# Will this change to a Trainium2 kernel pass its check?

The kernel runs 3 model parts in a row (pythia, gemma, granited) on the 8 cores of one Trainium2 chip. It is written with Tile and Bass and kept as a source tree under src/, which a build step joins into one file. The check builds it, runs it in the instruction-level simulator with the race detector on, and compares the outputs with a reference. The source before the change passes.

## The change

~~~diff
--- a/src/common/plan.py
+++ b/src/common/plan.py
@@ -29,15 +29,18 @@
         **stack(82944, mine=5632),
     },
     "granited": {
-        **stack(0, gu01=16384, xm=2048, q0=12288, act=6144, gu00=16384, small=2048, o0=8192, q1=8192, gain=2048),
-        **stack(73728, gu10=16384, gu11=16384, d00=8192, d01=8192, d10=8192, d11=8192, recv2=3968),
-        **stack(143232, k0=8192, v1=8192),
-        **stack(178176, recv=6144, const=18304, kv1=4096),
-        **stack(63488, rows=4096),
-        **stack(63488, v0=8192),
-        **stack(130656, kv0=4096),
-        **stack(156192, xt=1024),
+        **stack(116736, kv_raw=4096, kv=4096, s0=8192, small=2048),
+        **stack(143360, s1=8192, s2=8192),
+        **stack(18432, s3=8192, s4=8192),
+        **stack(55296, s5=8192, s6=8192),
+        **stack(36864, s7=8192, s8=8192),
+        **stack(73728, s9=8192),
+        **stack(92160, s10=8192, s11=8192, s12=8192),
+        **stack(135168, s13=8192),
+        **stack(0, act=6144, xm=2048, gain=2048, recv2=3968, xt=1024),
+        **stack(178176, recv=6144, const=18304),
         **stack(184320, gain_rows=4096),
+        **stack(82944, rows=4096),
     },
 }
 LIVE = (
@@ -48,12 +51,13 @@
     "pythia: y, gemma: w_qkv first xT0 xT1 wo wr w0 qkv mixT q low att xs",
     "gemma: wo wr w0 h2 mixT low x1T mlp tok first xs x1 w2",
     "gemma: hid3 hid0 hid2 hid1 wo wr w0 h2 w1 w2 low x1T mlp tok first xs x1, shared: shared",
-    "gemma: hid1 hid2 hid3 wo w0 down1 out mine tok first xs x1, granited: q0 k0 const",
-    "gemma: hid2 hid3 wo w0 down1 out mine tok first xs x1, granited: q0 k0 o0 v0 const",
-    "gemma: hid3 wo w0 down1 out mine tok first xs x1, granited: q0 k0 o0 v0 gu00 xt act small gain kv0 const recv",
-    "gemma: out mine tok first xs x1, granited: q0 k0 o0 v0 gu00 gu01 xm recv2 xt act small gain kv0 const recv",
-    "gemma: out, granited: gu01 xm q0 act gu00 small o0 q1 gain gu10 gu11 d00 d01 d10 d11 recv2 k0 v1 kv1 const recv,"
-    "shared: shared",
+    "gemma: hid0 hid1 hid2 hid3 wo w0 down1 out mine tok first xs x1, granited: kv_raw kv s0 small s1 s2 const recv",
+    "gemma: hid1 hid2 hid3 wo w0 down1 out mine tok first xs x1, granited: kv_raw kv s0 small s1 s2 s3 s4 const recv",
+    "gemma: hid2 hid3 wo w0 down1 out mine tok first xs x1, granited: kv_raw kv s0 small s1 s2 s3 s4 s5 s6 const recv",
+    "gemma: hid3 wo w0 down1 out mine tok first xs x1,"
+    "granited: kv_raw kv s0 small s1 s2 s3 s4 s5 s6 s7 s8 const recv",
+    "gemma: out mine tok first xs x1, granited: kv_raw kv s0 small s1 s2 s3 s4 s5 s6 s7 s8 s9 s10 s11 s12 s13 const"
+    " recv act xm gain recv2 xt, shared: shared",
 )
 BANKS = {
     "pythia": {
--- a/src/granited/keys.py
+++ b/src/granited/keys.py
@@ -24,7 +24,7 @@
     bank_pipeline(k.keys_relay, "key_blocks", steps, banks, [kc, ident])
 def join_kv(k, layer):
     wk, wv = of(k, layer, "wk", "wv")
-    t = k.map.turn("kv1" if layer else "kv0", "wkv", [128, KCH, 2 * E], n=1)
+    t = k.map.turn("kv", "wkv", [128, KCH, 2 * E], n=1)
     k.nc.scalar.copy(t[:, :, 0:E], wk[:])
     k.nc.gpsimd.tensor_copy(t[:, :, E:], wv[:])
     return t
--- a/src/granited/loads.py
+++ b/src/granited/loads.py
@@ -2,9 +2,11 @@
 from src.common.stream import Batches, Load, whole
 from src.granited.config import E, HID, KCH, LAYERS, OWN
 from src.granited.plan import place
-PLAN = (3, 2, 2, 2, 2, 1, 3, 2, 3, 1, 4, 1, 4, 1, 1, 1)
+PLAN = (4, 2, 2, 2, 3, 2, 2, 3, 2, 2, 2, 2, 2, 1, 1, 1)
 def tile(k, name, layer, shape):
-    out = k.streamed[name, layer] = place(k, name, layer, [128] + shape)
+    region = place(name, layer)
+    k.map.free(region)
+    out = k.streamed[name, layer] = k.map.tile(region, f"{name}_{layer}", [128] + shape)
     return out
 def of(k, layer, *names):
     return [k.streamed[name, layer] for name in names]
@@ -13,7 +15,9 @@
 def wq(k, l):
     return [whole(tile(k, "wq", l, [KCH, 256]), rows(k, "w_q", l))]
 def wkv(k, l):
-    return [whole(tile(k, name, l, [KCH, E]), rows(k, "w_" + name[1], l)) for name in ("wk", "wv")]
+    for name in ("wk", "wv"):
+        k.streamed[name, l] = k.map.turn("kv_raw", name, [128, KCH, E], n=1)
+    return [whole(k.streamed[name, l], rows(k, "w_" + name[1], l)) for name in ("wk", "wv")]
 def kc(k, l):
     src = k.ins["k_past"][l].rearrange("b o (q s) e -> (b o q) s e", q=4)
     out = tile(k, "kc", l, [64 * E])
--- a/src/granited/mlp.py
+++ b/src/granited/mlp.py
@@ -1,7 +1,7 @@
 from src.common.base import ACTF, ALU, BF16, F32
 from src.common.exchange import row_halves
 from src.common.matmul import blockwise
-from src.granited.attention import act, behind
+from src.granited.attention import act
 from src.granited.config import BATCH, KCH, LAYERS
 from src.granited.loads import of
 from src.granited.norm import gram, mean_square, rstd, scaled_input, small
@@ -40,7 +40,6 @@
     at = lambda rank, row: 32 * (rank % 4) + row // 4
     place = lambda rank, rows: hg[at(rank, rows.start) : at(rank, rows.stop), rank // 4, :]
     k.ex.all_gather(row_halves(place, send), hg, 32)
-    behind(k, l, "hid")
     return hg
 def down(k, l, hg):
     ps = k.bank("mm", [128, 2, BATCH])
--- a/src/granited/plan.py
+++ b/src/granited/plan.py
@@ -2,20 +2,14 @@
 from src.common.base import F32
 from src.common.layer import Layer
 from src.granited.config import BATCH, D, KCH, KT_PITCH, LAYERS, OWN
-PLACES = {
-    "kc": ("k0", "d10", "d00"), "wq": ("q0", "q1", "q0"), "wk": ("q0",) * 3, "wv": ("q0",) * 3,
-    "vc": ("v0", "v1", "v1"), "wo": ("o0", "d11", "d01"),
-    "wgu0": ("gu00", "gu10", "gu00"), "wgu1": ("gu00", "gu10", "gu00"),
-    "wgu2": ("gu01", "gu11", "gu01"), "wgu3": ("gu01", "gu11", "gu01"),
-    "wd0": ("d00", "k0", "d00"), "wd1": ("d01", "o0", "d01"),
-}
-SHARED = ("q0", "gu00", "gu01", "gu10", "gu11")
-def place(k, name, layer, shape):
-    region = PLACES[name][layer]
-    if region in SHARED:
-        return k.map.turn(region, name, shape, n=1)
-    k.map.free(region)
-    return k.map.tile(region, f"{name}_{layer}", shape)
+UNITS = ("kc", "wq", "vc", "wo", "wgu0", "wgu1", "wgu2", "wgu3", "wd0", "wd1")
+SLOTS = (
+    (0, 1, 2, 3, 4, 5, 6, 7, 8, 9),
+    (10, 11, 12, 13, 0, 1, 2, 3, 4, 5),
+    (6, 7, 8, 9, 10, 11, 12, 13, 0, 1),
+)
+def place(name, layer):
+    return f"s{SLOTS[layer][UNITS.index(name)]}"
 def begin(program, ins, out):
     k = Layer(program, Map(program.arena, "granited"), ins, out)
     m, c, k.streamed, k.behind_send = k.map, {}, {}, {}
--- a/src/schedule.py
+++ b/src/schedule.py
@@ -55,23 +55,25 @@
     k.loads, k.keys_relay = granited_loads.batches(k), Relay(k, "keys", ("pe", "dve", "act"))
     load_small(k)
     later_groups(g)
+    k.loads.advance()
     steps = prepare(k)
     tiles = down(g, steps)
     run(tiles, 1)
     k.loads.advance(g.last_part)
     run(tiles, 1)
     k.loads.advance(g.last_part)
+    store_tile(g, 0)
     run(tiles, 1)
     k.loads.advance(g.last_part)
+    store_tile(g, 1)
     run(tiles)
     run(steps)
     k.loads.advance(g.last_part)
     take_input(k, next_rows(g))
+    k.behind_send[0, "x"], k.behind_send[1, "mix"] = [lambda: store_tile(g, 2)], [lambda: store_tile(g, 3)]
     mix = first_attention(k, lambda: finish_last(g))
     behind_attention(k, 0, mix)
     g.ex_out.settle()
-    for what, some in (("mix", (0,)), ("x", (1, 2)), ("hid", (3,))):
-        k.behind_send[LAYERS - 1, what] = [lambda t=t: store_tile(g, t) for t in some]
     return k
 def schedule(program, ins, outs):
     p = pythia_stages(program, ins["pythia"], outs[0])
~~~

## Review

The diff moves kc, wq, vc, wo, wgu0 to wgu3, wd0 and wd1 into slots s0 to s13, changes PLAN to a new tuple, and moves the four store_tile calls in src/schedule.py. In which order do load_small, prepare, down, k.loads.advance, store_tile, first_attention and settle stand, and what calls begin for granited?

~~~text
$ cat -n src/schedule.py | sed -n '1,80p'
1	from src.common.order import run
2	from src.common.relay import Relay
3	from src.gemma import loads as gemma_loads
4	from src.gemma import plan as gemma_plan
5	from src.gemma.down import down, finish_last, next_rows, store_tile
6	from src.gemma.gate_up import later_groups
7	from src.gemma.heads import attention, first_pair, first_tile, k_and_v, open_kv, second_pair
8	from src.gemma.middle import first_group, output_projections
9	from src.granited import loads as granited_loads
10	from src.granited import plan as granited_plan
11	from src.granited.config import LAYERS
12	from src.granited.consts import load_small
13	from src.granited.layers import behind_attention, first_attention, layer, prepare, take_input
14	from src.pythia import loads as pythia_loads
15	from src.pythia import plan as pythia_plan
16	from src.pythia.down import down as pythia_down
17	from src.pythia.head import head
18	from src.pythia.second import second
19	from src.pythia.up import up_beside_attention, up_rest
20	def pythia_stages(program, ins, out):
21	    k = pythia_plan.begin(program, ins, out)
22	    k.loads = pythia_loads.batches(k)
23	    k.loads.advance()
24	    head(k)
25	    second(k)
26	    k.loads.advance()
27	    up_beside_attention(k)
28	    up_rest(k)
29	    return k
30	def pythia_to_gemma(program, p, ins, out):
31	    parts = pythia_down(p)
32	    run(parts, 1)
33	    k = gemma_plan.begin(program, ins, out)
34	    k.loads = gemma_loads.batches(k)
35	    k.loads.advance()
36	    run(parts, 1)
37	    k.x = p.y
38	    gemma_plan.allocate_attention(k)
39	    k.loads.advance()
40	    open_kv(k)
41	    first_tile(k)
42	    run(parts)
43	    first_pair(k)
44	    k.loads.advance()
45	    k_and_v(k)
46	    p.sums.settle()
47	    second_pair(k)
48	    return k
49	def gemma_stages(k):
50	    last = attention(k)
51	    output_projections(k, last)
52	    first_group(k)
53	def gemma_to_granited(program, g, ins, out):
54	    k = granited_plan.begin(program, ins, out)
55	    k.loads, k.keys_relay = granited_loads.batches(k), Relay(k, "keys", ("pe", "dve", "act"))
56	    load_small(k)
57	    later_groups(g)
58	    steps = prepare(k)
59	    tiles = down(g, steps)
60	    run(tiles, 1)
61	    k.loads.advance(g.last_part)
62	    run(tiles, 1)
63	    k.loads.advance(g.last_part)
64	    run(tiles, 1)
65	    k.loads.advance(g.last_part)
66	    run(tiles)
67	    run(steps)
68	    k.loads.advance(g.last_part)
69	    take_input(k, next_rows(g))
70	    mix = first_attention(k, lambda: finish_last(g))
71	    behind_attention(k, 0, mix)
72	    g.ex_out.settle()
73	    for what, some in (("mix", (0,)), ("x", (1, 2)), ("hid", (3,))):
74	        k.behind_send[LAYERS - 1, what] = [lambda t=t: store_tile(g, t) for t in some]
75	    return k
76	def schedule(program, ins, outs):
77	    p = pythia_stages(program, ins["pythia"], outs[0])
78	    g = pythia_to_gemma(program, p, ins["gemma"], outs[1])
79	    gemma_stages(g)
80	    r = gemma_to_granited(program, g, ins["granited"], outs[2])
~~~

src/schedule.py lines 54 to 75 give the order: begin, load_small, later_groups, prepare, four steps of down with advances between, take_input, first_attention with finish_last, behind_attention, settle at line 72, and only then the old store_tile hooks. Line 5 imports store_tile and finish_last from src/gemma/down.py. What does store_tile read, what writes that, and where do next_rows, finish_last and ex_out stand?

~~~text
$ cat -n src/gemma/down.py | sed -n '1,75p'
1	from src.common.base import F32, P
2	from src.common.exchange import open_block, row_halves
3	from src.common.handover import store
4	from src.common.matmul import accumulate
5	from src.common.order import run
6	from src.common.vector import add_scaled, times
7	from src.gemma.config import COLS, D, NG, NT
8	from src.gemma.consts import row_gain
9	from src.gemma.oproj import my_share, scale, share
10	from src.gemma.plan import allocate_down
11	ORDER = [(r, g, j) for some in (range(6), (6, 7)) for g in range(NG) for r in some for j in range(3)]
12	def product(k, t, beside):
13	    z, half = k.bank("down", [P, COLS]), len(ORDER) // 2
14	    pairs = [(k.hid[t, g][:, r, j, :], k.w_down[9 * r + 3 * g + j]) for r, g, j in ORDER]
15	    accumulate(k.nc, z[:], pairs[:half], last=False)
16	    run(beside, 1)
17	    accumulate(k.nc, z[:], pairs[half:], first=False)
18	    my_share(k, t, "z", z[:])
19	    k.last_part = times(k.nc, k.zg[t % 2][:], z[:], k.g_m2[:])
20	def finish(k, t):
21	    add_scaled(k.nc, k.out_mine[t][:], k.zg[t % 2][:], scale(k, t, "z"), k.x1[:, t, :])
22	    rows = k.out_rows[t]
23	    if t:
24	        k.ex_out.root(rows, k.out_mine[t][:], lambda rank: rows[:, rank, :])
25	    else:
26	        k.ex_out.all_gather(row_halves(lambda rank, part: rows[part, rank, :], k.out_mine[t]), rows, 32)
27	def store_tile(k, t):
28	    store(k, k.nc.sync, slice(P * t, P * t + P), slice(0, D), k.out_rows[t][:].rearrange("p r c -> p (r c)"))
29	def next_rows(k):
30	    return k.out_rows[0][0:32].rearrange("p r c -> p (r c)")[:, 0:2048]
31	def down(k, beside):
32	    allocate_down(k)
33	    k.map.free("xs")
34	    k.g_m2 = row_gain(k, k.map.tile("xs", "g_m2", [P, COLS], F32), 1)
35	    k.ex_out = open_block(k, "gemma_out", [k.rows["z"], *k.out_rows], 2 * NT, 6)
36	    for t in range(NT):
37	        product(k, t, beside if t else iter(()))
38	        share(k, t, "z")
39	        if t:
40	            finish(k, t - 1)
41	        else:
42	            k.ex_hid.settle()
43	        run(beside, 1)
44	        yield
45	def finish_last(k):
46	    finish(k, NT - 1)
~~~

src/gemma/down.py line 28 reads out_rows[t] on nc.sync; lines 22 to 26 fill it through ex_out, with root for t above 0 and all_gather for t 0. Line 2 imports open_block from src/common/exchange.py. How does settle wait, and is a reader such as store_tile guarded before settle?

~~~text
$ cat -n src/common/exchange.py | sed -n '1,80p'
1	import concourse.bass as bass
2	from src.common.base import GROUP, N_CORES
3	from src.common.routes import BY_XOR, TO_ROOT, arms, engines, route
4	RING = 59
5	class Exchange:
6	    def __init__(self, tc):
7	        self.tc, self.blocks = tc, []
8	def open_block(k, name, outs, arrivals, lanes, pile=False):
9	    blocks = k.exchange.blocks
10	    blocks.append(Block(k.exchange.tc, name, outs, arrivals, lanes, pile, first=not blocks))
11	    return blocks[-1]
12	class Block:
13	    def __init__(self, tc, name, outs, arrivals, lanes, pile, first):
14	        self.tc, self.pile = tc, pile
15	        n = RING if first else arrivals + lanes
16	        self.block = tc.collective(replica_groups=GROUP, shared_outs=[o[:] for o in outs], sems=n, stream=name)
17	        self.cc = self.block.__enter__()
18	        slots = list(self.cc.sems)[n - arrivals - lanes :]
19	        self.arrivals, self.lanes = slots[:arrivals], slots[arrivals:]
20	        self.unread = []
21	        self.expected = {}
22	    def arrival(self):
23	        sem = self.arrivals.pop(0)
24	        self.expected[id(sem)] = 0
25	        return sem
26	    def landed(self, sem, acquire):
27	        return self.cc.wait_inc(sem, self.expected.pop(id(sem)), acquire=[a[:] for a in acquire])
28	    def turn(self):
29	        self.lanes.append(self.lanes.pop(0))
30	    def _lane(self):
31	        lane = self.lanes[0]
32	        if not self.pile:
33	            self.turn()
34	            while any(u[0] is lane for u in self.unread):
35	                self.settle_oldest()
36	        return lane
37	    def settle_oldest(self):
38	        lane = self.unread[0][0]
39	        mine = [u for u in self.unread if u[0] is lane]
40	        self.unread = [u for u in self.unread if u[0] is not lane]
41	        count = sum(u[1] for u in mine)
42	        sources = [source for u in mine for source in u[2]]
43	        self.cc.wait_inc(lane, count, acquire_for_writing=sources, block_collective=True)
44	    def settle(self, keep=0):
45	        while len(self.unread) > keep:
46	            self.settle_oldest()
47	    def release(self, tile):
48	        while any(source.tensor.name == tile[:].tensor.name for u in self.unread for source in u[2]):
49	            self.settle_oldest()
50	    def _sent(self, lane, count, sources):
51	        if self.block is not None:
52	            self.block.__exit__(None, None, None)
53	            self.block = None
54	        self.unread.append((lane, count, sources))
55	    def broadcast(self, dst, src, to=None, **pattern):
56	        arrived, lane = to or self.arrivals.pop(0), self._lane()
57	        inc = self.cc.remote_dma_broadcast_einops(dst, src, remote_sem=arrived, local_sem=lane, **pattern)
58	        self._sent(lane, self.tc.nc.gpsimd.remote_dma_broadcast_local_sem_inc, [src])
59	        if to is None:
60	            self.cc.wait_inc(arrived, inc, acquire=[dst])
61	        else:
62	            self.expected[id(to)] += inc
63	    def everyone(self, dst, src, pattern):
64	        self.broadcast(dst, src, repeat=pattern)
65	    def direct(self, sends, landing, packets=None):
66	        arrived, lane = self.arrivals.pop(0), self._lane()
67	        due, sent = [], set()
68	        for rank, chip in arms(self.tc):
69	            due = due or arriving(sends, chip)
70	            mine = [(route(chip[rank], chip[to], mask), chip[to], dst, src) for to, mask, dst, src in sends(rank, chip)]
71	            self.cc.remote_dma_fused([transfer(*one, arrived, packets) for one in mine], local_sem=lane)
72	            sent.add(sum(engines(mask) for mask, *_ in mine))
73	            if len(set(due)) > 1 and due[rank]:
74	                self.cc.wait_inc(arrived, due[rank], acquire=[landing[:]])
75	        (count,) = sent
76	        self._sent(lane, count, [src for *_, src in mine])
77	        if len(set(due)) == 1:
78	            self.cc.wait_inc(arrived, due[0], acquire=[landing[:]])
79	    def to_mate(self, dst, src, landing):
80	        self.direct(lambda rank, chip: [(rank ^ 1, None, dst(rank), src(rank))], landing)
~~~

src/common/exchange.py shows that a reader is guarded by the arrival wait_inc with acquire of the landing tile, at lines 60, 74 and 78; settle waits on local lanes for the sources. The calls prepare, take_input, first_attention and behind_attention come from src/granited/layers.py, by src/schedule.py line 13; the hooks behind_send are filled at lines 73 and 74. Where is a hook key consumed there?

~~~text
$ cat -n src/granited/layers.py | sed -n '1,75p'
1	from src.common.base import ACTF
2	from src.common.exchange import open_block
3	from src.common.handover import own_columns
4	from src.granited.attention import attention, behind
5	from src.granited.config import LAYERS, OWN
6	from src.granited.consts import (
7	    build_early, build_late, build_patterns, build_rotations, gain_tile, transpose_rows, zero_backgrounds,
8	)
9	from src.granited.keys import BLOCKS, join_kv, key_blocks
10	from src.granited.mlp import down, mlp
11	from src.granited.residual import add_and_gather, finish, open_output, project_out, transpose_own
12	def constants(k):
13	    build_early(k)
14	    build_patterns(k)
15	    zero_backgrounds(k)
16	def prepare(k):
17	    constants(k)
18	    k.gains = transpose_rows(k, k.gain_rows[:], "const", "gains")
19	    yield
20	    build_rotations(k)
21	    build_late(k)
22	    yield
23	    for block in BLOCKS:
24	        key_blocks(k, 0, [block])
25	        yield
26	def take_input(k, x):
27	    own_columns(k, k.own[:], x, OWN)
28	    k.xt = transpose_rows(k, x, "xt", "xt_in")
29	    k.gain_a = gain_tile(k, "g_a", 0)
30	def first_attention(k, beside_scores):
31	    k.ex = open_block(k, "granited", list(k.recv.values()), 4 * LAYERS - 1, 2)
32	    k.nc.scalar.preload_act_table(ACTF.Sqrt)
33	    mg = attention(k, 0, k.xt, k.gain_a, None, lambda: join_kv(k, 0), beside_scores)
34	    k.xr = transpose_own(k)
35	    return mg
36	def layer(k, l):
37	    gain = gain_tile(k, "g_a", l)
38	    wkv = join_kv(k, l)
39	    behind_attention(k, l, attention(k, l, k.xt, gain, wkv))
40	def behind_attention(k, l, mg):
41	    gain = gain_tile(k, "g_m", l)
42	    ps = project_out(k, l, mg)
43	    k.xr = add_and_gather(k, ps, k.xr, k.recv["xm", l % 2])
44	    behind(k, l, "x")
45	    if l == LAYERS - 1:
46	        open_output(k)
47	    hg = mlp(k, l, k.recv["xm", l % 2], gain)
48	    if l + 1 < LAYERS:
49	        key_blocks(k, l + 1, BLOCKS[:2])
50	    ps = down(k, l, hg)
51	    if l + 1 < LAYERS:
52	        k.xt = k.recv["xa", l % 2]
53	        k.xr = add_and_gather(k, ps, k.xr, k.xt)
54	        key_blocks(k, l + 1, BLOCKS[2:])
55	    else:
56	        finish(k, ps, k.xr)
~~~

src/granited/layers.py lines 31 to 44 place the hooks "x" of layer 0 after finish_last, and lines 23 to 24 show that key_blocks of layer 0 runs inside prepare, so kc must be placed before. Hazards so far: bytes of slots against gemma tiles, DMA queue order for stores, and slot reuse. Which offsets do the tiles of gemma and granited take, and how does LIVE enter?

~~~text
$ cat -n src/common/plan.py | sed -n '1,80p'
1	SBUF_BYTES = 212480
2	ALIGN = 32
3	def stack(at, **sizes):
4	    out = {}
5	    for name, size in sizes.items():
6	        assert size % ALIGN == 0, (name, size)
7	        out[name] = (at, size)
8	        at += size
9	    assert at <= SBUF_BYTES, (out, at)
10	    return out
11	REGIONS = {
12	    "shared": stack(210688, shared=1792),
13	    "pythia": {
14	        **stack(0, wup=51200, hmT=20480, head=89600),
15	        **stack(161280, att=28960, hid=10240, mix=3072, early=4480, late=2656),
16	        **stack(0, res=10560, part0=5120),
17	        **stack(16384, y=20480),
18	        **stack(64512, part1=5120, spare=4096),
19	        **stack(94720, dn=66560, recv=20480, sum=7680),
20	    },
21	    "gemma": {
22	        **stack(36864, w_qkv=18432, xT0=9216, xT1=9216, wo=9216, wr=9216, w0=24576, qkv=18432, mixT=16384, q=8192),
23	        **stack(184320, low=5920, att=12384),
24	        **stack(0, hid3=18432, hid0=18432, hid2=18432, hid1=18432),
25	        **stack(116736, h2=18432, w1=24576, w2=24576),
26	        **stack(190240, x1T=4096, mlp=8288, tok=928, first=2176, xs=2304, x1=2656),
27	        **stack(135168, down1=8064),
28	        **stack(159744, out=18432),
29	        **stack(82944, mine=5632),
30	    },
31	    "granited": {
32	        **stack(0, gu01=16384, xm=2048, q0=12288, act=6144, gu00=16384, small=2048, o0=8192, q1=8192, gain=2048),
33	        **stack(73728, gu10=16384, gu11=16384, d00=8192, d01=8192, d10=8192, d11=8192, recv2=3968),
34	        **stack(143232, k0=8192, v1=8192),
35	        **stack(178176, recv=6144, const=18304, kv1=4096),
36	        **stack(63488, rows=4096),
37	        **stack(63488, v0=8192),
38	        **stack(130656, kv0=4096),
39	        **stack(156192, xt=1024),
40	        **stack(184320, gain_rows=4096),
41	    },
42	}
43	LIVE = (
44	    "pythia: wup hmT head att hid mix early late",
45	    "pythia: wup hmT dn att hid mix early late",
46	    "pythia: res part0 y part1 spare dn recv sum hid mix late, gemma: w_qkv wo wr first",
47	    "pythia: res part0 y part1 spare recv sum late, gemma: w_qkv first xT0 wo wr w0 qkv mixT q att xs",
48	    "pythia: y, gemma: w_qkv first xT0 xT1 wo wr w0 qkv mixT q low att xs",
49	    "gemma: wo wr w0 h2 mixT low x1T mlp tok first xs x1 w2",
50	    "gemma: hid3 hid0 hid2 hid1 wo wr w0 h2 w1 w2 low x1T mlp tok first xs x1, shared: shared",
51	    "gemma: hid1 hid2 hid3 wo w0 down1 out mine tok first xs x1, granited: q0 k0 const",
52	    "gemma: hid2 hid3 wo w0 down1 out mine tok first xs x1, granited: q0 k0 o0 v0 const",
53	    "gemma: hid3 wo w0 down1 out mine tok first xs x1, granited: q0 k0 o0 v0 gu00 xt act small gain kv0 const recv",
54	    "gemma: out mine tok first xs x1, granited: q0 k0 o0 v0 gu00 gu01 xm recv2 xt act small gain kv0 const recv",
55	    "gemma: out, granited: gu01 xm q0 act gu00 small o0 q1 gain gu10 gu11 d00 d01 d10 d11 recv2 k0 v1 kv1 const recv,"
56	    "shared: shared",
57	)
58	BANKS = {
59	    "pythia": {
60	        "warm": (3,), "ga": (6,), "rot": (2,), "norm": (4, 5, 6, 7), "norm3": (6, 7, 6), "qkv": (0, 1, 2, 3, 4, 5),
61	        "qkt": (0, 1, 5, 6), "scores": (2,), "probs": (3,), "values": (7,), "mix": (6,), "bup": (6,),
62	        "up": (4, 5, 0, 1), "down": (0, 1, 2, 3), "sums": (4, 5),
63	    },
64	    "gemma": {
65	        "xT": (0, 1, 6), "k": (2,), "v": (3,), "rot": (7,), "q": (4, 5), "scores": (6,), "probs": (1,), "mix": (7,),
66	        "gain": (7, 2), "warm": (4, 5, 5, 5), "row": (1,), "y": (2, 3), "mean_y": (0,), "mean_x": (6,), "x1T": (0, 7),
67	        "r2": (6,), "unit": (4, 5, 2, 3), "unit_relay": (2, 3, 4, 5, 0, 1), "down": (6, 7), "mean_z": (0,),
68	    },
69	    "granited": {"s": (6,), "kt": (5, 0), "mm": (1, 2, 3), "small": (4,)},
70	}
71	def check():
72	    for line in LIVE:
73	        used = []
74	        for part in line.split(","):
75	            layer, names = part.strip().split(":")
76	            used += [(*REGIONS[layer][name], f"{layer} {name}") for name in names.split()]
77	        used.sort()
78	        for (a, size, one), (b, _, other) in zip(used, used[1:]):
79	            assert a + size <= b, f"{one} overlaps {other}: {line}"
~~~

src/common/plan.py lines 11 to 42 give the offsets, and lines 71 to 79 check each line of LIVE for overlaps. The diff's loads file imports Batches, Load and whole from src/common/stream.py. When does advance issue a batch, on which queue, and does it wait for anything that could block it?

~~~text
$ cat -n src/common/stream.py | sed -n '1,60p'
1	from typing import Any, NamedTuple
2	from src.common.order import after as order_after
3	SEMS = 24
4	class Load(NamedTuple):
5	    tiles: Any
6	    parts: Any
7	def whole(tile, source):
8	    return Load([tile], [(tile[:], source)])
9	def in_steps(tile, source, step):
10	    n = tile.shape[1]
11	    return Load([tile], [(tile[:, i : i + step], source[:, i : i + step]) for i in range(0, n, step)])
12	class Stream:
13	    def __init__(self, tc):
14	        self.tc, self.nc = tc, tc.nc
15	        self.sems = [tc.alloc_semaphore(f"load{i}") for i in range(SEMS)]
16	        self.at = 0
17	    def section(self, name, loads, after=None):
18	        done, issued, count = {}, [], [0] * SEMS
19	        for load in loads:
20	            for part in load.parts:
21	                n = self.at
22	                self.at = (n + 1) % SEMS
23	                count[n] += 16
24	                issued.append((self.sems[n], count[n], part))
25	                done.setdefault(issued[-1][:2], []).extend(tile[:] for tile in load.tiles)
26	        with self.tc.tile_critical(name=name, done=done) as section:
27	            if after is not None:
28	                order_after(self.tc, section, after, "a section of the stream", sync=True)
29	            for i, (sem, value, (dst, src)) in enumerate(issued):
30	                if i >= SEMS:
31	                    self.nc.sync.wait_ge(*issued[i - SEMS][:2])
32	                self.nc.sync.dma_start(out=dst, in_=src).then_inc(sem, 16)
33	    def beside(self, queue, dst, src):
34	        queue.dma_start(out=dst, in_=src)
35	class Batches:
36	    def __init__(self, stream, name, units, plan):
37	        self.stream, self.name, self.units = stream, name, list(units)
38	        self.plan, self.made = list(plan), 0
39	    def advance(self, after=None):
40	        n = self.plan.pop(0) if self.plan else 0
41	        loads = [load for unit in self.units[:n] for load in unit()]
42	        del self.units[:n]
43	        self.made += 1
44	        if loads:
45	            self.stream.section(f"{self.name}{self.made}", loads, after)
~~~

src/common/stream.py lines 17 to 45 show sections on nc.sync with semaphore values restarting per section; advance takes PLAN entries one by one. src/common/plan.py line 29 puts mine at 82944 to 88576, where the diff also puts rows at 82944. In src/granited, where is each region placed or freed, and where do advance and behind stand?

~~~text
$ grep -rnE 'advance\(|behind|"rows"|map\.(turn|tile|free)|m\.(turn|tile|free)|release\(|join_kv|of\(k, l' src/granited
src/granited/layers.py:4:from src.granited.attention import attention, behind
src/granited/layers.py:9:from src.granited.keys import BLOCKS, join_kv, key_blocks
src/granited/layers.py:33:    mg = attention(k, 0, k.xt, k.gain_a, None, lambda: join_kv(k, 0), beside_scores)
src/granited/layers.py:38:    wkv = join_kv(k, l)
src/granited/layers.py:39:    behind_attention(k, l, attention(k, l, k.xt, gain, wkv))
src/granited/layers.py:40:def behind_attention(k, l, mg):
src/granited/layers.py:44:    behind(k, l, "x")
src/granited/norm.py:6:    return k.map.turn("small", f"{name}{cols}", [128, cols], dtype)
src/granited/norm.py:15:    xg = k.map.turn("act", "xg", [128, KCH, BATCH], n=1)
src/granited/mlp.py:4:from src.granited.attention import act, behind
src/granited/mlp.py:22:    gu, ms = gate_up(k, xg, of(k, l, "wgu0", "wgu1", "wgu2", "wgu3"), lambda: mean_square(k, parts, spread))
src/granited/mlp.py:36:    k.loads.advance(gate)
src/granited/mlp.py:37:    send = k.map.turn("act", "h_send", [128, 128])
src/granited/mlp.py:43:    behind(k, l, "hid")
src/granited/mlp.py:47:    for a, wd in enumerate(of(k, l, "wd0", "wd1")):
src/granited/mlp.py:53:        k.loads.advance(last)
src/granited/consts.py:53:    out = k.map.tile(region, name, [128, KCH, n])
src/granited/consts.py:57:    t = k.map.turn("gain", "gain_" + name, [128, KCH, BATCH], n=1)
src/granited/plan.py:16:        return k.map.turn(region, name, shape, n=1)
src/granited/plan.py:17:    k.map.free(region)
src/granited/plan.py:18:    return k.map.tile(region, f"{name}_{layer}", shape)
src/granited/plan.py:21:    m, c, k.streamed, k.behind_send = k.map, {}, {}, {}
src/granited/plan.py:22:    k.gain_rows = m.tile("gain_rows", "gain_rows", [2 * LAYERS, D])
src/granited/plan.py:29:        c[name] = m.tile("const", name, [128] + shape)
src/granited/plan.py:30:    c["wide"], c["one"] = m.tile("const", "wide", [1, 2, 4, 32]), m.tile("const", "one", [1, 1])
src/granited/plan.py:31:    c["cs"] = m.tile("const", "cos_sin", [128, 2], F32)
src/granited/plan.py:32:    k.own = m.tile("const", "x_own", [BATCH, OWN])
src/granited/plan.py:40:            k.recv[name, l] = m.tile(region, f"{name}_{l}", [128] + shape)
src/granited/attention.py:9:def behind(k, l, what):
src/granited/attention.py:10:    for step in k.behind_send.get((l, what), ()):
src/granited/attention.py:13:    return k.map.turn("act", name, shape, dtype, n=1)
src/granited/attention.py:45:    (wq,) = of(k, l, "wq")
src/granited/attention.py:53:        k.loads.advance(k.last_rotated)
src/granited/attention.py:109:    mix = value_matmuls(k, *of(k, l, "vc"))
src/granited/attention.py:114:    send = k.map.turn("act", "mix_send", [64, 2, 2 * BATCH])
src/granited/attention.py:117:    k.loads.advance(gate)
src/granited/attention.py:120:    behind(k, l, "mix")
src/granited/loads.py:9:def of(k, layer, *names):
src/granited/residual.py:12:    xr = k.map.turn("recv2", "xr", [128, 2, BATCH], F32)
src/granited/residual.py:16:    ps, (wo,) = k.bank("mm", [128, 2, BATCH]), of(k, l, "wo")
(50 lines in all)
~~~

The grep showed advance at src/granited/attention.py lines 53 and 117 and src/granited/mlp.py lines 36 and 53, behind at attention.py line 120 and mlp.py line 43, and placement in src/granited/plan.py line 16 onward; rows did not show before the cut at 40 lines. How is the advance at src/granited/attention.py line 53 conditioned, and which streamed tiles are read before it?

~~~text
$ cat -n src/granited/attention.py | sed -n '1,80p'
1	from src.common.base import ACTF, ALU, BF16, F32
2	from src.common.matmul import accumulate, blockwise
3	from src.common.order import apart
4	from src.common.softmax import exp_rows, row_shift
5	from src.common.vector import add_scaled
6	from src.granited.config import BATCH, E, GRP, KCH
7	from src.granited.loads import of
8	from src.granited.norm import gram, mean_square, rstd, scaled_input, small
9	def behind(k, l, what):
10	    for step in k.behind_send.get((l, what), ()):
11	        step()
12	def act(k, name, shape, dtype=BF16):
13	    return k.map.turn("act", name, shape, dtype, n=1)
14	def qkv_matmuls(k, xg, wq, wkv, between):
15	    ps = k.bank("mm", [128, 3, BATCH])
16	    for c in range(KCH):
17	        for j in range(2):
18	            w = wq[:, c, 128 * j : 128 * j + 128]
19	            blockwise(k.nc, ps[:, j, :], w, xg[:, c, :], c == 0 and j == 0, c == KCH - 1)
20	    mid = between()
21	    accumulate(k.nc, ps[:, 2, :], [(wkv[:, c, :], xg[:, c, :]) for c in range(KCH)], first=False, skip_group_check=True)
22	    return ps, mid
23	def rotate(k, qkv):
24	    ps = k.bank("mm", [128, GRP, BATCH])
25	    ps_k = k.bank("small", [128, BATCH])
26	    for g in range(GRP):
27	        blockwise(k.nc, ps[:, g, :], k.const[f"rot_q{g % 2}"][:], qkv[:, g // 2, :], g == 0, True)
28	    k.last_rotated = accumulate(k.nc, ps_k[:], [(k.const["rot_k"][:], qkv[:, 2, :])])
29	    return ps, ps_k
30	def scores(k):
31	    qx, kt, ps = k.const["qx"], k.const["kt"], k.bank("s", [128, 2, 512])
32	    for i in range(8):
33	        for j in range(4):
34	            for c in range(2):
35	                b, rows = 8 * j + i, slice(64 * c, 64 * c + 64)
36	                lo = 32 * b - 4 * i
37	                out = ps[32 * j : 32 * j + 32, c, 0:129]
38	                blockwise(k.nc, out, qx[rows, lo : lo + 32], kt[rows, b, 0:129], i == 0, i == 7)
39	    return ps
40	def projections(k, l, xt, gain, wkv, beside_norm):
41	    v, s, c = k.nc.vector, k.nc.scalar, k.const
42	    g = gram(k, xt)
43	    xg, parts = scaled_input(k, xt, gain, g, BATCH)
44	    wkv = beside_norm() or wkv
45	    (wq,) = of(k, l, "wq")
46	    ps, ms = qkv_matmuls(k, xg, wq, wkv, lambda: mean_square(k, parts, c["ones"][:]))
47	    r = rstd(k, ms)
48	    qkv = act(k, "qkv", [128, 3, BATCH])
49	    s.copy(qkv[:], ps[:])
50	    s.preload_act_table(ACTF.Exp)
51	    rot, rot_k = rotate(k, qkv)
52	    if l == 0:
53	        k.loads.advance(k.last_rotated)
54	    v.tensor_mul(
55	        c["qx"][:, 0 : 32 * BATCH].rearrange("p (b f) -> p b f", f=32)[:, :, 0:GRP],
56	        rot[:].rearrange("p g b -> p b g"), r[:].unsqueeze(2).to_broadcast([128, BATCH, GRP]),
57	    )
58	    v.tensor_mul(c["kt"][:, :, 128:129], rot_k[:].unsqueeze(2), r[:].unsqueeze(2))
59	    return qkv, r
60	def new_values(k, qkv, r):
61	    vrep = act(k, "vrep", [128, BATCH, GRP])
62	    spread = lambda t: t.unsqueeze(2).to_broadcast([64, BATCH, GRP])
63	    k.nc.gpsimd.tensor_mul(vrep[64:128], spread(qkv[64:128, 2, :]), spread(r[64:128, :]))
64	    vx = k.bank("small", [128, E], BF16)
65	    k.nc.tensor.transpose(vx[:], vrep[64:128].rearrange("p b g -> p (b g)"), k.consts.ident[64:128, 64:128])
66	    return vx
67	def spread_probs(k, p):
68	    v, s, t, ident, ptx = k.nc.vector, k.nc.scalar, k.nc.tensor, k.consts.ident, k.const["ptx"]
69	    blocks = ptx[:, :, 0 : 16 * 32].rearrange("p a (b f) -> p a b f", f=32)
70	    for cc in range(2):
71	        pt = k.bank("mm", [128, 2, 128], BF16)
72	        for h in range(2):
73	            for b2 in range(2):
74	                t.transpose(pt[64 * b2 : 64 * b2 + 64, h, :], p[:, cc, 64 * h : 64 * h + 64], ident[:])
75	        src = pt[:].rearrange("p h (b x g) -> p h b x g", x=2, g=GRP)
76	        even = v.tensor_copy(blocks[0:64, 2 * cc : 2 * cc + 2, :, 0:4], src[0:64, :, :, 0])
77	        odd = s.copy(blocks[64:128, 2 * cc : 2 * cc + 2, :, 4:8], src[64:128, :, :, 1])
78	        apart(k.tc, odd, even, "one PSUM bank, but different quadrants")
79	def value_matmuls(k, vc):
80	    ptx, mix = k.const["ptx"], k.bank("mm", [128, E])
~~~

src/granited/attention.py lines 44 to 53 show join_kv before the layer-0 advance, so wk of layer 0 is read in program order before kv_raw turns to layer 1; the read ended at line 80, so the code around line 117 stays unprinted. The diff's PLAN counts units in src/granited/loads.py. In what order do the units come, and into how many parts is each load cut against the 24 semaphores?

~~~text
$ cat -n src/granited/loads.py | sed -n '1,60p'
1	from functools import partial
2	from src.common.stream import Batches, Load, whole
3	from src.granited.config import E, HID, KCH, LAYERS, OWN
4	from src.granited.plan import place
5	PLAN = (3, 2, 2, 2, 2, 1, 3, 2, 3, 1, 4, 1, 4, 1, 1, 1)
6	def tile(k, name, layer, shape):
7	    out = k.streamed[name, layer] = place(k, name, layer, [128] + shape)
8	    return out
9	def of(k, layer, *names):
10	    return [k.streamed[name, layer] for name in names]
11	def rows(k, name, l):
12	    return k.ins[name][l].rearrange("(p c) n -> p c n", c=KCH)
13	def wq(k, l):
14	    return [whole(tile(k, "wq", l, [KCH, 256]), rows(k, "w_q", l))]
15	def wkv(k, l):
16	    return [whole(tile(k, name, l, [KCH, E]), rows(k, "w_" + name[1], l)) for name in ("wk", "wv")]
17	def kc(k, l):
18	    src = k.ins["k_past"][l].rearrange("b o (q s) e -> (b o q) s e", q=4)
19	    out = tile(k, "kc", l, [64 * E])
20	    return [Load([out], [(out[:].rearrange("p (s e) -> p s e", e=E), src)])]
21	def vc(k, l):
22	    src = k.ins["v_past"][l].rearrange("(b1 b2) o (p c) e -> (b2 o p) b1 (c e)", b2=2, c=4)
23	    return [whole(tile(k, "vc", l, [16, 4 * E]), src)]
24	def wo(k, l):
25	    return [whole(tile(k, "wo", l, [KCH, OWN]), k.ins["w_o"][l].rearrange("(c p) n -> p c n", p=128))]
26	def wgu(k, l, quarter):
27	    out, chunks = tile(k, f"wgu{quarter}", l, [2, 4, HID]), slice(4 * quarter, 4 * quarter + 4)
28	    return [Load([out], [(out[:, i], rows(k, name, l)[:, chunks, :]) for i, name in enumerate(("w_gate", "w_up"))])]
29	def wd(k, l, a):
30	    src = k.ins["w_down"][l].rearrange("(a p c) n -> a p c n", a=2, c=KCH)
31	    return [whole(tile(k, f"wd{a}", l, [KCH, OWN]), src[a])]
32	def batches(k):
33	    units = [partial(kc, k, 0)]
34	    for l in range(LAYERS):
35	        units += [partial(load, k, l) for load in (wq, wkv, vc, wo)]
36	        units += [partial(wgu, k, l, quarter) for quarter in range(4)]
37	        units += [partial(wd, k, l, a) for a in range(2)]
38	        units += [partial(kc, k, l + 1)] * (l + 1 < LAYERS)
39	    return Batches(k.stream, "granited", units, PLAN)
~~~

src/granited/loads.py lines 32 to 39 give kc, wq, wkv, vc, wo, wgu0 to wgu3, wd0, wd1 per layer; wk and wv add two parts and each wgu two, so the diff's first batch has five parts. It now starts before down's product has read w_down. Where does lib/concourse treat done in tile_critical, and does it show a rule for a later section that reuses a semaphore?

~~~text
$ grep -rnE 'def tile_critical|done: |done\.items|done is not None|in done|_done\b|collective\(' lib/concourse
(library or docs, not printed)
~~~

The grep pointed to lib/concourse/tile_rust.pyi lines 849 to 854, the stub of tile_critical with its done argument; it did not show the reuse rule. What does the library say there about a second section with the same semaphores?

~~~text
$ cat -n lib/concourse/tile_rust.pyi | sed -n '845,924p'
(library or docs, not printed)
~~~

lib/concourse/tile_rust.pyi lines 845 to 924 give the signature of tile_critical but no reuse rule for done, so that rule stays unshown. The case matters if a semaphore of the new first batch, now before product, still serves a w_down part. src/schedule.py line 3 names the gemma loads. How many parts do w_down and its predecessors have there, and in what order?

~~~text
$ cat -n src/gemma/loads.py | sed -n '1,75p'
1	from functools import partial
2	from src.common.base import N_CORES, P
3	from src.common.stream import Batches, Load, in_steps, whole
4	from src.gemma.config import COLS
5	def projections(k):
6	    rows = lambda name: k.ins[name].rearrange("(p k) c -> p k c", p=P)
7	    k_and_v = [in_steps(k.wk, rows("w_k"), 6), in_steps(k.wv, rows("w_v"), 6)]
8	    return [whole(k.ga_raw, k.ins["g_a"].rearrange("(p k) -> p k", p=P)), *k_and_v, in_steps(k.wq, rows("w_q"), 6)]
9	def tables(k):
10	    parts = [(k.rot_raw[:, i, :, :], k.ins[n].rearrange("(t p) e -> p t e", p=P)) for i, n in enumerate(("cos", "sin"))]
11	    return [Load([k.rot_raw], parts)]
12	def small_gains(k):
13	    rows = [(k.g2_raw[:, i, :], k.ins[n].rearrange("(o c) -> o c", o=1)) for i, n in enumerate(("g_a2", "g_m2"))]
14	    main, rest = k.ins["g_m"][0:256], k.ins["g_m"][256:288]
15	    return [
16	        Load([k.g2_raw], rows),
17	        whole(k.gm_raw, main.rearrange("(p j) -> p j", j=2)),
18	        whole(k.gr_raw, rest.rearrange("(i j) -> i j", j=2)),
19	    ]
20	def output_weights(k):
21	    return [in_steps(k.wo, k.ins["w_o"].rearrange("(k p) c -> p k c", p=P), 2)]
22	def rest(k, name):
23	    w, pieces = k.w_rest[name], []
24	    for r in range(N_CORES):
25	        rows = k.ins[name][COLS * r + 256 : COLS * (r + 1), :].rearrange("(i j) c -> i j c", j=2)
26	        pieces.append((w[16 * r : 16 * r + 16, :, :], rows))
27	    return [Load([w], pieces)]
28	def main_rows(k, name, g, step):
29	    if (name, g) not in k.w_all:
30	        k.w_all[name, g] = k.map.tile(f"w{g}", f"{name}{g}", [P, 16, 384])
31	    w, cols = k.w_all[name, g], slice(384 * g, 384 * (g + 1))
32	    dst = w[:].rearrange("p (R j) c -> p R j c", j=2)
33	    src = k.ins[name].rearrange("(R q) c -> R q c", q=COLS)[:, 0:256, cols].rearrange("R (p j) c -> p R j c", j=2)
34	    pieces = [(r, j) for r in range(0, N_CORES, step) for j in range(2)]
35	    return [Load([w], [(dst[:, r : r + step, j, :], src[:, r : r + step, j, :]) for r, j in pieces])]
36	def down(k, region, count):
37	    k.map.free(region)
38	    rows, loads = k.ins["w_down"].rearrange("(n i p) c -> n p i c", p=P, i=2), []
39	    for _ in range(count):
40	        n = len(k.w_down) // 2
41	        w = k.map.tile(region, f"w_down{n}", [P, 2, COLS])
42	        k.w_down += [w[:, 0, :], w[:, 1, :]]
43	        loads.append(whole(w, rows[n]))
44	    return loads
45	def batches(k):
46	    gate_up = lambda g, step: [partial(main_rows, k, name, g, step) for name in ("w_gate", "w_up")]
47	    first = [partial(projections, k), partial(small_gains, k), partial(output_weights, k)]
48	    first += [partial(rest, k, "w_gate"), partial(rest, k, "w_up")]
49	    units = [partial(tables, k), *gate_up(0, 2), *gate_up(1, 8), *gate_up(2, 8)]
50	    units += [partial(down, k, *place) for place in (("wo", 8), ("w0", 21), ("down1", 7))]
51	    return Batches(k.stream, "gemma", first + units, (5, 1, 2, 2, 3, 1, 1))
~~~

src/gemma/loads.py lines 46 to 51 show w_down as the last 36 parts (8 plus 21 plus 7), more than the 24 semaphores, so the base already wraps among w_down parts, and the first granited batch meets the same case. What lib does there stays unshown.

## Verdict

1. The change gives kc, wq, vc, wo, wgu0 to wgu3, wd0 and wd1 slots s0 to s13, starts the first batch before prepare, and moves gemma's stores forward.
2. Bytes: s0, small, kv_raw and kv lie in h2's bytes, s1 and s2 in w1's beyond down1 (143232). s3 to s8 lie in hid0, hid1 and hid2, likely read by the products before batches 2, 3 and 4. s9 to s11 come after the last product. s13 crosses down1 but likely follows in layer 0. rows (82944) crosses mine; its user was not printed, so this stays open, likely late.
3. Slot reuse: loads.py lines 32 to 39 with the new PLAN put kc and wq of layer 1 in batch 5, and wk and wv in batch 6, after join_kv (attention.py lines 44 to 53). Later reuse likely follows the old readers; attention.py line 117 and the bodies in mlp.py were not read.
4. Stores: down.py lines 39 to 46 emit finish 0 and 1 before store_tile 0 and 1; finish 2 and finish_last likely precede the hooks. exchange.py lines 60, 74 and 78 acquire arrivals. No cycle through nc.sync is seen; store itself was not read.
5. The main risk is semaphore reuse in stream.py lines 18 to 32: batch 1 starts with w_down unread. The 36 w_down parts already wrap over 24 semaphores, so the library likely orders such reuse. The stub did not prove it, so this stays open. Passing weighs more.

Forecast: passes.

## The check

~~~text
tile_stack_pythia_gemma_granited.py: 50 modules, 2486 lines
Relative error of output 0 in the simulator: 3.905e-03
Relative error of output 1 in the simulator: 6.765e-03
Relative error of output 2 in the simulator: 7.908e-03
1 passed
~~~

## What the pass rests on

The check passed, with all three outputs close to the reference. Safety seems to rest on the PLAN counts, which keep a slot from being freed before its old weight is read; tile in the diff calls k.map.free before k.map.tile. Where are free, tile and turn of Map defined?

~~~text
$ grep -rnE 'class Map|def free|def turn|def tile\(|class Arena|\.release\(' src
src/pythia/down.py:42:            k.sums.release(parts[n - 2])
src/gemma/qkv.py:40:def turn(k, out, raw, cols, scratch):
src/gemma/gate_up.py:69:                k.ex_hid.release(k.hid_mine[n % BUFFERS])
src/common/arena.py:11:class Arena:
src/common/arena.py:18:class Map:
src/common/arena.py:29:    def tile(self, region, name, shape, dtype=BF16):
src/common/arena.py:34:    def turn(self, region, name, shape, dtype=BF16, n=2):
src/common/arena.py:42:    def free(self, *regions):
src/common/exchange.py:28:    def turn(self):
src/granited/loads.py:6:def tile(k, name, layer, shape):
~~~

The grep showed Arena at line 11, Map at line 18, and tile, turn and free at lines 29, 34 and 42 of src/common/arena.py. What does free do to a tile that still has readers emitted later?

~~~text
$ cat -n src/common/arena.py | sed -n '1,55p'
1	from src.common.base import BF16, BYTES, F32
2	from src.common.plan import ALIGN, BANKS, REGIONS, check
3	BANK_BYTES = 2048
4	def tile_bytes(shape, dtype):
5	    size = BYTES[dtype]
6	    for n in shape[1:]:
7	        size *= n
8	    return (size + ALIGN - 1) // ALIGN * ALIGN
9	def by_slice(steps, tiles):
10	    return [(tile, i) for (a, b), tile in zip(steps, tiles) for i in range(b - a)]
11	class Arena:
12	    def __init__(self, sbuf, psum):
13	        check()
14	        self.sbuf, self.psum, self.made = sbuf, psum, 0
15	    def bank(self, n, shape, dtype=F32, name="ps"):
16	        self.made += 1
17	        return self.psum.tile(list(shape), dtype, name=f"{name}_{self.made}", offset=n * BANK_BYTES)
18	class Map:
19	    def __init__(self, arena, layer):
20	        self.arena, self.regions, self.banks = arena, REGIONS[layer], BANKS.get(layer, {})
21	        self.used, self.turns = dict.fromkeys(self.regions, 0), {}
22	        self.calls = dict.fromkeys(self.banks, 0)
23	    def _reserve(self, region, name, size):
24	        start, room = self.regions[region]
25	        at = self.used[region]
26	        assert at + size <= room, (region, name, at, size, room)
27	        self.used[region] = at + size
28	        return start + at
29	    def tile(self, region, name, shape, dtype=BF16):
30	        at = self._reserve(region, name, tile_bytes(shape, dtype))
31	        return self.arena.sbuf.tile(list(shape), dtype, name=name, offset=at)
32	    def tiles(self, region, name, n, shape, dtype=BF16):
33	        return [self.tile(region, f"{name}{i}", shape, dtype) for i in range(n)]
34	    def turn(self, region, name, shape, dtype=BF16, n=2):
35	        size = tile_bytes(shape, dtype)
36	        if (region, name) not in self.turns:
37	            self.turns[region, name] = [self._reserve(region, name, n * size), size, 0]
38	        at, room, count = ring = self.turns[region, name]
39	        assert size <= room, (region, name, size, room)
40	        ring[2] += 1
41	        return self.arena.sbuf.tile(list(shape), dtype, name=name, offset=at + count % n * room)
42	    def free(self, *regions):
43	        for region in regions:
44	            self.used[region] = 0
45	            for key in [k for k in self.turns if k[0] == region]:
46	                del self.turns[key]
47	    def bank(self, use, shape, dtype=F32):
48	        banks = self.banks[use]
49	        n = banks[self.calls[use] % len(banks)]
50	        self.calls[use] += 1
51	        return self.arena.bank(n, shape, dtype, use)
~~~

src/common/arena.py lines 42 to 46 show that free sets a region's offset counter to 0 and drops its entries in turns, and line 31 asks the pool for a tile at that offset; neither line checks later readers. The guard is thus likely the program order of advance and readers. At src/granited/attention.py line 117, which weights of layer 0 have been read by then?

~~~text
$ cat -n src/granited/attention.py | sed -n '79,122p'
79	def value_matmuls(k, vc):
80	    ptx, mix = k.const["ptx"], k.bank("mm", [128, E])
81	    for cc in range(2):
82	        for h in range(2):
83	            for i in range(4):
84	                for j in range(4):
85	                    b1, c4 = 4 * j + i, 2 * h + cc
86	                    lo = 32 * b1 - 8 * i
87	                    probs, values = ptx[:, 2 * cc + h, lo : lo + 32], vc[:, b1, E * c4 : E * c4 + E]
88	                    first, last = (cc, h, i) == (0, 0, 0), (cc, h, i) == (1, 1, 3)
89	                    blockwise(k.nc, mix[32 * j : 32 * j + 32, :], probs, values, first, last)
90	    return mix
91	def attention(k, l, xt, gain, wkv, beside_norm=lambda: None, beside_scores=lambda: None):
92	    v, s, t = k.nc.vector, k.nc.scalar, k.nc.tensor
93	    qkv, r = projections(k, l, xt, gain, wkv, beside_norm)
94	    s_ps = scores(k)
95	    vx = new_values(k, qkv, r)
96	    beside_scores()
97	    bias, sums, pn, tot, rinv, pr = (small(k, name, 1) for name in ("bias", "sums", "pn", "tot", "rinv", "pr"))
98	    row_shift(k.nc, bias[:], s_ps[:, :, 0:129])
99	    p = act(k, "p", [128, 2, 128])
100	    exp_rows(k.nc, p[:], s_ps[:, :, 0:128], bias[:], total=sums[:])
101	    exp_rows(k.nc, pn[:], s_ps[:, 0, 128:129], bias[:])
102	    spread_probs(k, p)
103	    v.tensor_add(tot[:], sums[:], pn[:])
104	    v.reciprocal(rinv[:], tot[:])
105	    v.tensor_mul(pr[:], pn[:], rinv[:])
106	    vxp = act(k, "vxp", [128, E], F32)
107	    v.tensor_scalar(out=vxp[:], in0=vx[:], scalar1=pr[:], scalar2=None, op0=ALU.mult)
108	    s.preload_act_table(ACTF.Sqrt)
109	    mix = value_matmuls(k, *of(k, l, "vc"))
110	    mixn = act(k, "mixn", [128, E])
111	    add_scaled(k.nc, mixn[:], mix[:], rinv[:], vxp[:])
112	    mt = k.bank("mm", [64, 128], BF16)
113	    gate = t.transpose(mt[:], mixn[:], k.consts.ident[:])
114	    send = k.map.turn("act", "mix_send", [64, 2, 2 * BATCH])
115	    by_group = mt[:].rearrange("p (b g1 g0) -> p g0 g1 b", g1=2, g0=2)
116	    v.tensor_copy(send[:].rearrange("p g0 (g1 b) -> p g0 g1 b", g1=2), by_group)
117	    k.loads.advance(gate)
118	    mg = k.recv["mg", l % 2]
119	    k.ex.all_gather(lambda rank: [(mg[64 * g0 : 64 * g0 + 64, rank, :], send[:, g0, :]) for g0 in range(2)], mg, 32)
120	    behind(k, l, "mix")
121	    return mg
~~~

src/granited/attention.py reads wq (lines 45 and 46, called at line 93) and vc (line 109) before the advance at line 117, while src/granited/layers.py line 42 calls project_out, the reader of wo, after attention. This trial moves three units from the eighth batch to the seventh. Does the kernel fail when s3 is given to wgu3 of layer 1 before wo of layer 0 is read?

The seventh and eighth counts of PLAN, 2 and 3, keep the slots of wo, wq and vc from changing hands before project_out. With 5 and 0, the advance at attention.py line 117 also places wgu3 of layer 1 in s3, where wo of layer 0 lies, though project_out reads wo later in the program. Map.free guards nothing, so the new tile likely waits for a release that the program places after it, and the build should stop in a deadlock.

~~~diff
--- a/src/granited/loads.py
+++ b/src/granited/loads.py
@@ -2,7 +2,7 @@
 from src.common.stream import Batches, Load, whole
 from src.granited.config import E, HID, KCH, LAYERS, OWN
 from src.granited.plan import place
-PLAN = (4, 2, 2, 2, 3, 2, 2, 3, 2, 2, 2, 2, 2, 1, 1, 1)
+PLAN = (4, 2, 2, 2, 3, 2, 5, 0, 2, 2, 2, 2, 2, 1, 1, 1)
 def tile(k, name, layer, shape):
     region = place(name, layer)
     k.map.free(region)
~~~

Deadlock at the build: Tile's scheduler likely reports core 0 waiting for a tile slot, with wgu3_1 waiting for the release of wo_0, whose reader in project_out comes later in program order.

~~~text
tile_stack_pythia_gemma_granited.py: 50 modules, 2486 lines
Relative error of output 0 in the simulator: 3.905e-03
Relative error of output 1 in the simulator: 6.765e-03
Relative error of output 2 in the simulator: 7.908e-03
1 passed
~~~

The trial passed, so the kernel did not fail when s3 was given away before project_out; Tile likely holds a load until the old tile's last reader. A failure then likely needs a reader that itself waits on that load. src/granited/layers.py lines 49 and 50 put key_blocks of layer 1 before down. At which lines does down read wd0 and wd1, and after what?

~~~text
$ cat -n src/granited/mlp.py | sed -n '18,56p'
18	    v, s, t = k.nc.vector, k.nc.scalar, k.nc.tensor
19	    g = gram(k, xt)
20	    xg, parts = scaled_input(k, xt, gain, g, 1)
21	    spread = k.const["rep_m"][:].rearrange("p q b -> p (q b)")
22	    gu, ms = gate_up(k, xg, of(k, l, "wgu0", "wgu1", "wgu2", "wgu3"), lambda: mean_square(k, parts, spread))
23	    r = rstd(k, ms)
24	    s.preload_act_table(ACTF.Tanh)
25	    hr = small(k, "hr", 1)
26	    v.tensor_scalar_mul(hr[:], r[:], 0.5)
27	    hz, th, zu = (act(k, name, [128, 128], F32) for name in ("hz", "th", "zu"))
28	    v.tensor_scalar(out=hz[:], in0=gu[:, 0, :], scalar1=hr[:], scalar2=None, op0=ALU.mult)
29	    s.activation(th[:], hz[:], ACTF.Tanh)
30	    v.scalar_tensor_tensor(out=zu[:], in0=gu[:, 1, :], scalar=r[:], in1=hz[:], op0=ALU.mult, op1=ALU.mult)
31	    s.preload_act_table(ACTF.Sqrt)
32	    hid = act(k, "hid", [128, 128])
33	    v.scalar_tensor_tensor(out=hid[:], in0=th[:], scalar=1.0, in1=zu[:], op0=ALU.add, op1=ALU.mult)
34	    ht = k.bank("mm", [128, 128], BF16)
35	    gate = t.transpose(ht[:], hid[:], k.consts.ident[:])
36	    k.loads.advance(gate)
37	    send = k.map.turn("act", "h_send", [128, 128])
38	    v.tensor_copy(send[:], ht[:])
39	    hg = k.recv["hg", l % 2]
40	    at = lambda rank, row: 32 * (rank % 4) + row // 4
41	    place = lambda rank, rows: hg[at(rank, rows.start) : at(rank, rows.stop), rank // 4, :]
42	    k.ex.all_gather(row_halves(place, send), hg, 32)
43	    return hg
44	def down(k, l, hg):
45	    ps = k.bank("mm", [128, 2, BATCH])
46	    for a, wd in enumerate(of(k, l, "wd0", "wd1")):
47	        for ch in range(KCH):
48	            for part in range(2):
49	                w, x = wd[:, ch, part::2], hg[:, a, BATCH * ch : BATCH * ch + BATCH]
50	                last = blockwise(k.nc, ps[:, part, :], w, x, (a, ch, part) == (0, 0, 0), (a, ch) == (1, KCH - 1))
51	    if l + 1 < LAYERS:
52	        k.loads.advance(last)
53	    return ps
~~~

src/granited/mlp.py lines 46 to 50 show down reading wd1 after the loads of the fifth batch, whose three units are wd1 of layer 0 and kc and wq of layer 1 by the PLAN and src/granited/loads.py. This trial gives kc of layer 1 the slot of wd1. Does the kernel fail when that slot must be vacated within one section?

SLOTS gives kc of layer 1 a slot, s10, apart from s9 of wd1 of layer 0. Both are loaded in the fifth batch, one section on nc.sync. In s9 the load of kc would have to wait until down has read wd1, yet down waits for the section that brings wd1, and the first key_blocks call of layer 1 stands before down. Without the separate buffer the waits likely close a cycle and the build should stop in a deadlock.

~~~diff
--- a/src/granited/plan.py
+++ b/src/granited/plan.py
@@ -5,7 +5,7 @@
 UNITS = ("kc", "wq", "vc", "wo", "wgu0", "wgu1", "wgu2", "wgu3", "wd0", "wd1")
 SLOTS = (
     (0, 1, 2, 3, 4, 5, 6, 7, 8, 9),
-    (10, 11, 12, 13, 0, 1, 2, 3, 4, 5),
+    (9, 11, 12, 13, 0, 1, 2, 3, 4, 5),
     (6, 7, 8, 9, 10, 11, 12, 13, 0, 1),
 )
 def place(name, layer):
~~~

Deadlock at the build: Tile's scheduler likely reports core 0 waiting for a tile slot, with kc_1 waiting for the release of wd1_0, which the section itself has yet to load.

~~~text
tile_stack_pythia_gemma_granited.py: 50 modules, 2486 lines
E   concourse.bass_interp.DeadlockException: Deadlock detected!
E   Tile kc_1_11434 (needed by I-15468, InstRemoteWaitInc from src/common/stream.py:26) is waiting for a slot of tag 'offset=73728 bytes=8192 bufs=1 align_bytes=32' of pool 'sbuf' (bufs=1); all of that tag's slots are held by wd1_0_11433.
E   If the tiles on a line above must be live at the same time, raise bufs= for their tag or give some of them another tag.
E   If tiles on the same bytes must be live at the same time, give one of them other bytes, for example with offset= or a larger ring window.
Core 0 deadlocked waiting for tile slot kc_1_11434 (space=SB, bytes=1048576, tag=Some("offset=73728 bytes=8192 bufs=1 align_bytes=32_sbuf_95")) in I-15468
(cores stuck: [0]; every core's waits and its program are in check.log)
1 failed
~~~

## Why

In src/granited/plan.py SLOTS gives wd1 of layer 0 slot s9 and kc of layer 1 slot s10, and granited's fifth batch loads both in one section. With kc moved to s9, Tile's scheduler stopped the build: kc_1, needed at src/common/stream.py line 26, waited for a slot held by wd1_0. That run bears out the separation; no run isolates the other slots, the moved stores or the semaphores.

The first try took a later reader for a deadlock: wgu3 of layer 1 got s3 ahead of project_out, the reader of wo, yet the check passed.

In these runs the build held with kc of layer 1 and wd1 of layer 0 on separate bytes, and failed with both, in one section, on the same bytes.

Read before the verdict: src/schedule.py:1-80, src/gemma/down.py:1-75, src/common/exchange.py:1-80, src/granited/layers.py:1-75, src/common/plan.py:1-80, src/common/stream.py:1-60, src/granited/attention.py:1-80, src/granited/loads.py:1-60, lib/concourse/tile_rust.pyi:845-924, src/gemma/loads.py:1-75.
